# Will this change to a Trainium2 kernel pass its check?

The kernel runs 3 model parts in a row (nomic, lumina, bloom560) on the 8 cores of one Trainium2 chip. It is written with Tile and Bass and kept as a source tree under src/, which a build step joins into one file. The check builds it, runs it in the instruction-level simulator with the race detector on, and compares the outputs with a reference. The source before the change passes.

## The change

~~~diff
--- a/src/bloom560/cache.py
+++ b/src/bloom560/cache.py
@@ -39,4 +39,7 @@
         for h in range(HEADS):
             pe.transpose(env, t[h * 64 : (h + 1) * 64, c, :], env.stream.take("b.k")[:, b, h, c, :])
     pe.copy(env, "act" if b % 2 else "dve", keys(env, b), t[:])
+def spare(env):
+    k, v = (env.stream.take(n)[:].rearrange("p b h c e -> p (b h c e)") for n in ("b.k", "b.v"))
+    return [x.rearrange("p (o c) -> p o c", o=8) for x in (k[:, 0:4096], k[:, 4096:8192], v[:, 0:4096])]
 
--- a/src/bloom560/chain.py
+++ b/src/bloom560/chain.py
@@ -1,6 +1,6 @@
 from src.bloom560 import attend, ffn, norm, qkv, tokens
 from src.bloom560.config import B_A, B_M, G_A, G_M
-def steps(env, first):
+def steps(env, block):
     state = {}
     def center(x, x_bf):
         state["c"] = norm.center(env, x, x_bf)
@@ -10,9 +10,8 @@
         state["x_bf"] = ffn.project(env)
     x = lambda: env.sb("b.x")[:]
     return [
-        lambda: tokens.gate_up(env, first("gate"), first("up")),
-        lambda: tokens.partial(env, first("down")),
-        None,
+        lambda: tokens.gate_up(env, block("gate"), block("up")),
+        lambda: tokens.partial(env, block("down")),
         None,
         None,
         lambda: (tokens.finish(env), center(x(), x())),
@@ -23,7 +22,6 @@
         None,
         lambda: attend.flip(env),
         lambda: attend.values(env),
-        None,
         None,
         None,
         project,
--- a/src/bloom560/plan.py
+++ b/src/bloom560/plan.py
@@ -9,8 +9,8 @@
 def buffers():
     wide = [P, KC, B]
     return [
-        Buffer("b.k", [P, B, HEADS, C, 64], BF, L_ATT, L_FFN),
-        Buffer("b.v", [P, B, HEADS, C, 64], BF, L_ATT, L_FFN),
+        Buffer("b.k", [P, B, HEADS, C, 64], BF, L_ATT, L_OUT),
+        Buffer("b.v", [P, B, HEADS, C, 64], BF, L_ATT, L_OUT),
         Buffer("b.rows", [VECS, P], BF, L_ATT, L_FFN),
         Buffer("b.vec", [P, VECS], F32, L_ATT, L_OUT),
         Buffer("b.slope", [ROWS, 1], BF, L_ATT, L_FFN),
@@ -57,5 +57,5 @@
     wo = [Load(f"b.wo{i}", [P, 4, KC * P], BF, [(lambda t: t[:], rows_of(ins["bloom560_w_o"])[:, 4 * i : 4 * i + 4])]) for i in range(2)]
     up = Load("b.up", [P, KC, HIDDEN], BF, [(lambda t: t[:], rows_of(ins["bloom560_w_up"]))])
     down = Load("b.down", [P, HIDDEN // P, KC * P], BF, [(lambda t: t[:], rows_of(ins["bloom560_w_down"]))])
-    return [(3, wqkv), (6, wo[0]), (6, wo[1]), (7, up), (7, down)]
+    return [(2, wqkv), (3, wo[0]), (3, wo[1]), (4, up), (4, down)]
 
--- a/src/bloom560/tokens.py
+++ b/src/bloom560/tokens.py
@@ -9,7 +9,7 @@
     t = env.ps(plan.XT, [P, KC, B], F32, "b.xt")
     for k in range(KC):
         nc.tensor.transpose(t[:, k, :], x1[0:B, k * P : (k + 1) * P], ident[0:B, 0:B])
-    pe.copy(env, "act", msg[:].rearrange("p (k b) -> p k b", b=B), env.sb("l.hT")[:, :, 0:B])
+    pe.copy(env, "act", msg[:].rearrange("p (k b) -> p k b", b=B), env.sb("l.hT")[:, 0, :, 0:B])
     pe.copy(env, "act", env.sb("b.x1own")[:].rearrange("p (k b) -> p k b", b=B), t[:])
     p = "R p c -> S p R c"
     env.exchange.gather((env.sb("b.msgs")[:], msg[:], p), (env.sb("b.x1s")[:], env.sb("b.x1own")[:], p), stream="bloom")
--- a/src/common/exchange.py
+++ b/src/common/exchange.py
@@ -1,18 +1,53 @@
-from src.common.types import EVERYONE
+from concourse import mybir
+from concourse.libnrt import PhysicalAddress, get_dma_mask_from_physical, logical_to_physical_core_id
+from concourse.replica_groups import get_hbm_peer
+from src.common.types import CORES, EVERYONE
+POOL = [mybir.EngineType.Pool]
+ARMS = 256
+def core_of(arm, rank):
+    logical = arm.logical - arm.logical % CORES + rank
+    to = PhysicalAddress.from_phys(logical_to_physical_core_id(logical, arm.node_id_4, trn_type="TRN2"))
+    return to, get_dma_mask_from_physical(arm.pa.phys, to.phys)
 class Exchange:
     def __init__(self, env):
-        self.env, self.tc = env, env.tc
+        self.env, self.tc, self.serial = env, env.tc, 0
+    def _quiet(self, tile, quiet):
+        if quiet:
+            self.env.stream.hold_next(tile)
+    def _open(self, outs, stream):
+        return self.tc.collective(replica_groups=EVERYONE, shared_outs=outs, sems=1, stream=stream)
     def _send(self, moves, how, stream=None, quiet=False):
-        if quiet:
-            self.env.stream.hold_next(moves[0][0])
-        with self.tc.collective(replica_groups=EVERYONE, shared_outs=[d for d, _, _ in moves], sems=1, stream=stream) as cc:
-            (sem,) = cc.sems
+        outs = [d for d, _, _ in moves]
+        self._quiet(outs[0], quiet)
+        with self._open(outs, stream) as cc:
             total = 0
             for dst, src, pattern in moves:
-                total += cc.remote_dma_broadcast_einops(dst, src, remote_sem=sem, **{how: pattern})
-            cc.wait_inc(sem, total, acquire=[d for d, _, _ in moves])
+                total += cc.remote_dma_broadcast_einops(dst, src, remote_sem=cc.sems[0], **{how: pattern})
+            cc.wait_inc(cc.sems[0], total, acquire=outs)
     def gather(self, *moves, **how):
         self._send(moves, "repeat", **how)
     def scatter(self, *moves, **how):
         self._send(moves, "rearrange", **how)
+    def _alone(self):
+        self.serial += 1
+        return f"alone{self.serial}"
+    def swap(self, dst, src, quiet=False):
+        self._quiet(dst, quiet)
+        with self._open([dst], self._alone()) as cc:
+            for arm in self.tc.SwitchCoreId(POOL, n=ARMS // 2):
+                peer = get_hbm_peer(arm.pa)
+                cc.remote_dma(
+                    dst, src, remote_sem=cc.sems[0], pid=peer.peer_pid, routing_id=peer.peer_routing_id, dma_engine_mask=peer.peer_dma_mask
+                )
+            cc.wait_inc(cc.sems[0], 16, acquire=[dst])
+    def to_first(self, slots, src):
+        whole = [s for s in slots]
+        with self._open(whole, self._alone()) as cc:
+            for arm in self.tc.SwitchCoreId(POOL, n=ARMS):
+                rank = arm.logical % CORES
+                first, mask = core_of(arm, 0)
+                cc.remote_dma(slots[rank], src, remote_sem=cc.sems[0], pid=first.pnc, routing_id=first.rid, dma_engine_mask=mask)
+                if rank == 0:
+                    masks = [get_dma_mask_from_physical(core_of(arm, r)[0].phys, first.phys) for r in range(CORES)]
+                    cc.wait_inc(cc.sems[0], sum(m.bit_count() for m in masks), acquire=whole)
 
--- a/src/lumina/config.py
+++ b/src/lumina/config.py
@@ -2,6 +2,6 @@
 HEADS = 3
 NT, NR = 8, 8
 KC, KZ = 12, 6
-BLOCK = 512
+BLOCK, BLOCKS = 512, 4
 MODS = 6
 
--- a/src/lumina/ffn.py
+++ b/src/lumina/ffn.py
@@ -1,46 +1,48 @@
 from src.common import glu, pe
-from src.common.types import BF, F32, P
+from src.common.types import ALU, BF, F32, P
 from src.lumina import plan
-from src.lumina.config import BLOCK, HIDDEN, KC
-N = HIDDEN // BLOCK
-def product(env, b, name, role):
+from src.lumina.config import BLOCKS, D, KC
+OWN, OTHER = 0, 1
+def product(env, b, half, name, role):
     w, hT = env.stream.take(f"l.{name}{b}"), env.sb("l.hT")
-    t = env.ps(role, [P, BLOCK], F32, f"l.{name}")
-    pe.accumulate(env, t[:], [(hT[:, k, :], w[:, k, :]) for k in range(KC)])
+    t = env.ps(role, [P, 2, 2, P], F32, f"l.{name}")
+    for j in range(2):
+        at = (2 * half + j) * P
+        pe.accumulate(env, t[:, j], [(w[:, k, at : at + P], hT[:, :, k, :]) for k in range(KC)])
     return t
-def flip(env, b, hid):
-    t = env.ps(plan.HIDT, [P, 4, P], BF, "l.hidt")
-    for j in range(4):
-        pe.transpose(env, t[:, j, :], hid[:, j * P : (j + 1) * P])
-    hidT = env.arena.next("l.hidT")
-    pe.copy(env, "dve", hidT[:], t[:])
-    return hidT
-def down(env, b, hidT, y):
-    w = env.stream.take(f"l.down{b}")
-    order = [(k, j) for k in range(4) for j in range(3)] if b < N - 1 else [(k, j) for j in range(3) for k in range(4)]
+def down(env, b, hidT, whose):
+    w, y, acc = env.stream.take(f"l.down{b}"), env.ps(plan.DOWN, [P, 3, 512], F32, "l.down"), env.arena.one("l.acc", whose)
+    order = [(k, j) for k in range(4) for j in range(3)] if b < BLOCKS - 1 else [(k, j) for j in range(3) for k in range(4)]
     for k, j in order:
-        kk = 4 * b + k
-        env.nc.tensor.matmul(y[:, j, :], lhsT=hidT[:, k, :], rhs=w[:, k, j * 512 : (j + 1) * 512], start=kk == 0, stop=kk == 4 * N - 1)
+        env.nc.tensor.matmul(y[:, j, :], lhsT=hidT[:, k, whose, :], rhs=w[:, k, j * 512 : (j + 1) * 512], start=k == 0, stop=k == 3)
+    flat = y[:].rearrange("p a b -> p (a b)")
+    if b == 0:
+        pe.copy(env, "act", acc[:], flat)
+    elif b < BLOCKS - 1:
+        env.nc.vector.tensor_tensor(out=acc[:], in0=acc[:], in1=flat, op=ALU.add)
+    elif whose == OTHER:
+        env.nc.vector.tensor_tensor(out=env.sb("l.give")[:], in0=acc[:], in1=flat, op=ALU.add)
+        env.exchange.swap(env.sb("l.got")[:], env.sb("l.give")[:])
+    return y
 def run(env, beside):
-    y = env.ps(plan.DOWN, [P, 3, 512], F32, "l.down")
-    for b in range(N + 1):
-        if b < N:
-            gate = product(env, b, "gate", plan.GATE)
+    last = None
+    for b in range(BLOCKS + 1):
+        hidT = env.arena.next("l.hidT") if b < BLOCKS else None
+        for half in range(2):
+            if b < BLOCKS:
+                gate = product(env, b, half, "gate", plan.GATE)
+                beside()
+                up = product(env, b, half, "up", plan.UP)
+                glu.gated(env, hidT[:, 2 * half : 2 * half + 2], gate[:], up[:], env.arena.next("l.th")[:], env.arena.next("l.tmp")[:])
+                beside()
             if b:
-                env.stream.done(f"l.gate{b}")
-            beside()
-            up = product(env, b, "up", plan.UP)
-            if b:
-                env.stream.done(f"l.up{b}")
-            hid = env.arena.next("l.hid")
-            glu.gated(env, hid[:], gate[:], up[:], env.arena.next("l.th")[:], env.arena.next("l.tmp")[:])
-            beside()
-        if b:
-            down(env, b - 1, hidT, y)
-            if b > 1:
-                env.stream.done(f"l.down{b - 1}")
-            beside()
-        if b < N:
-            hidT = flip(env, b, hid)
+                y = down(env, b - 1, last, (OTHER, OWN)[half])
+                beside()
+        if 0 < b < BLOCKS:
+            env.stream.done(f"l.gate{b}")
+            env.stream.done(f"l.up{b}")
+        if b > 1:
+            env.stream.done(f"l.down{b - 1}")
+        last = hidT
     return y
 
--- a/src/lumina/finish.py
+++ b/src/lumina/finish.py
@@ -1,14 +1,19 @@
-from src.common.types import ALU, BF, P
+from src.common.types import ALU, CORES
 from src.lumina.config import D
 W = D // 3
-def finish(env, ff):
-    v, y, x1, mod5 = env.nc.vector, env.sb("l.y"), env.sb("l.x1"), env.stream.take("l.mod5")
+def prepare(env):
+    v, acc, mod5 = env.nc.vector, env.arena.one("l.acc", 0), env.stream.take("l.mod5")
+    v.tensor_tensor(out=acc[:], in0=acc[:], in1=env.sb("l.got")[:], op=ALU.add)
+    v.tensor_tensor(out=acc[:], in0=acc[:], in1=mod5[:], op=ALU.mult)
+    v.tensor_tensor(out=acc[:], in0=acc[:], in1=env.sb("l.x1")[:], op=ALU.add)
+def finish(env, ff, spare):
+    v, y, acc, mod5 = env.nc.vector, env.sb("l.y"), env.arena.one("l.acc", 0), env.stream.take("l.mod5")
     for j in range(3):
         cols, t = slice(j * W, (j + 1) * W), env.arena.next("l.lnf")
         v.tensor_tensor(out=t[:], in0=ff[:, j, :], in1=mod5[:, cols], op=ALU.mult)
-        v.tensor_tensor(out=y[:, cols], in0=t[:], in1=x1[:, cols], op=ALU.add)
-        a = env.stream.take(f"l.all{j}")
-        env.exchange.gather((a[:], y[:, cols], "R p c -> S p R c"))
+        v.tensor_tensor(out=y[:, cols], in0=t[:], in1=acc[:, cols], op=ALU.add)
+        a = spare[j]
+        env.exchange.to_first([a[:, r, :] for r in range(CORES)], y[:, cols])
         for h in range(2):
             out = env.outs[1][512 * h : 512 * (h + 1), cols].rearrange("(o j) c -> j o c", j=64)
             env.nc.sync.dma_start(out=out, in_=a[64 * h : 64 * h + 64])
--- a/src/lumina/mix.py
+++ b/src/lumina/mix.py
@@ -39,5 +39,6 @@
         for k in range(KC // 2):
             at = (i * KC // 2 + k) * P
             pe.transpose(env, ps[:, k, :], h[:, at : at + P])
-        pe.copy(env, "act" if i else "dve", env.sb("l.hT")[:, i * KC // 2 : (i + 1) * KC // 2, :], ps[:])
+        pe.copy(env, "act" if i else "dve", env.sb("l.hT")[:, 0, i * KC // 2 : (i + 1) * KC // 2, :], ps[:])
+    env.exchange.swap(env.sb("l.hT")[:, 1], env.sb("l.hT")[:, 0])
 
--- a/src/lumina/plan.py
+++ b/src/lumina/plan.py
@@ -4,13 +4,13 @@
 from src.common.stages import L_ATT, L_FFN, L_MIX, L_OUT, L_QKV, N_FFN, N_LOAD, N_MIX, N_OUT
 from src.common.stream import Load
 from src.common.types import BF, F32, P
-from src.lumina.config import BLOCK, D, HEADS, HIDDEN, KC, KZ, MODS, NR, NT
+from src.lumina.config import BLOCK, BLOCKS, D, HEADS, HIDDEN, KC, KZ, MODS, NR, NT
 COND, MOD, BIAS, WIDE, WARM = (7, 1, 1), (0, 1, 1), (4, 2, 1), (6, 1, 1), (5, 1, 1)
 QKV, TR0 = (0, 2, 2), (6, 1, 2)
 ATT = {"s0": ((0, 1, 3), (3, 1, 3)), "s": ((0, 1, 1), (1, 1, 1)), "st": (2, 2, 2), "pv": (6, 2, 1), "tr": (0, 1, 1), "tr0": TR0}
 MIXT = (6, 1, 2)
 PROJ, ROWT = (0, 3, 1), (3, 1, 2)
-GATE, UP, HIDT, DOWN = (0, 1, 1), (1, 1, 1), (2, 1, 1), (3, 3, 1)
+GATE, UP, DOWN = (0, 1, 1), (1, 1, 1), (2, 3, 1)
 def buffers(last):
     w = 3 * HEADS * 64
     return attention.buffers("l.", NT, NR, HEADS, L_QKV, L_ATT) + [
@@ -42,11 +42,13 @@
         Buffer("l.h", [P, D], BF, L_MIX, L_MIX),
         Buffer("l.ln", [P, D], F32, L_MIX, L_MIX),
         Buffer("l.lnf", [P, D // 3], F32, L_OUT, L_OUT, copies=2),
-        Buffer("l.hT", [P, KC, P], BF, L_MIX, L_FFN),
-        Buffer("l.hid", [P, BLOCK], BF, L_FFN, L_FFN, copies=2),
-        Buffer("l.hidT", [P, BLOCK // P, P], BF, L_FFN, L_FFN, copies=2),
-        Buffer("l.th", [P, BLOCK], BF, L_FFN, L_FFN, copies=2),
-        Buffer("l.tmp", [P, BLOCK], F32, L_FFN, L_FFN, copies=2),
+        Buffer("l.hT", [P, 2, KC, P], BF, L_ATT, L_FFN),
+        Buffer("l.hidT", [P, BLOCK // P, 2, P], BF, L_FFN, L_FFN, copies=2),
+        Buffer("l.th", [P, 2, 2, P], BF, L_FFN, L_FFN, copies=2),
+        Buffer("l.tmp", [P, 2, 2, P], F32, L_FFN, L_FFN, copies=2),
+        Buffer("l.acc", [P, D], F32, L_FFN, L_OUT, copies=2),
+        Buffer("l.give", [P, D], BF, L_FFN, L_OUT),
+        Buffer("l.got", [P, D], BF, L_ATT, L_OUT),
         Buffer("l.y", [P, D], BF, L_OUT, last),
     ]
 def chunks(w, row, n):
@@ -59,7 +61,7 @@
         parts.append((lambda t, i=i: t[:, :, i * 192 : (i + 1) * 192], chunks(ins["lumina_w_" + n], 0, KC)))
     return out + [Load("l.wqkv", [P, KC, 3 * HEADS * 64], BF, parts)]
 def block_loads(env, i):
-    at = ((env.pid + i) % (HIDDEN // BLOCK)) * BLOCK
+    at = (env.pid % 2) * (HIDDEN // 2) + ((env.pid // 2 + i) % BLOCKS) * BLOCK
     out = []
     for n in ("gate", "up"):
         src = env.ins["lumina_w_" + n][:, bass.ds(at, BLOCK)].rearrange("(k p) c -> p k c", p=P)
@@ -76,16 +78,14 @@
     flat = mods[:, :].rearrange("(m c) p -> m (c p)", m=MODS)
     wide = [(lambda t, m=m: t[:, m - 2, :], flat[m, :].partition_broadcast(P)) for m in range(2, 5)]
     wide = [Load("l.wide", [P, 3, D], BF, wide, buffer="l.wide"), Load("l.mod5", [P, D], BF, [(lambda t: t[:], flat[5, :].partition_broadcast(P))], buffer="l.mod5")]
-    blocks = [block_loads(env, i) for i in range(HIDDEN // BLOCK)]
+    blocks = [block_loads(env, i) for i in range(BLOCKS)]
     use = blocks[0][0:2] + blocks[1][0:2] + blocks[0][2:]
     for i in range(2, len(blocks)):
         use += blocks[i][0:2] + blocks[i - 1][2:]
     use += blocks[-1][2:]
     use[4:4] = cache + wide
     for i, ld in beside:
-        at = use.index(blocks[i][1])
+        at = use.index(blocks[i][0]) if i < BLOCKS else use.index(blocks[-1][2])
         use[at:at] = [ld]
     return mods, out + use
-def last_loads():
-    return [Load(f"l.all{j}", [P, 8, D // 3], BF, []) for j in range(3)]
 
--- a/src/nomic/ffn.py
+++ b/src/nomic/ffn.py
@@ -20,7 +20,8 @@
     return y
 def up_extra(env, q):
     hT, hid = env.sb("n.hxT"), env.sb("n.hidx")
-    ps = [env.ps(role, [P, 2 * N, EXTRA], F32, tag) for role, tag in ((plan.X_GATE, "n.xgate"), (plan.X_UP, "n.xup"))]
+    roles = plan.X_LATE if q else plan.X_EARLY
+    ps = [env.ps(role, [P, 2 * N, EXTRA], F32, tag) for role, tag in zip(roles, ("n.xgate", "n.xup"))]
     for b in (2 * q, 2 * q + 1):
         w = env.stream.take(f"n.gu{b}")
         for i in range(2):
--- a/src/nomic/plan.py
+++ b/src/nomic/plan.py
@@ -10,7 +10,7 @@
 PROJ_MAIN, PROJ_EXTRA, ROWT, SHARE = (0, 2, 1), (7, 1, 1), (2, 1, 1), (6, 1, 1)
 GATE, UP, DOWN_MAIN = (0, 1, 2), (2, 1, 2), (4, 2, 1)
 ZT = (6, 1, 1)
-X_GATE, X_UP, X_DOWN = (0, 1, 2), (2, 1, 2), (4, 1, 1)
+X_EARLY, X_LATE, X_DOWN = ((6, 1, 1), (7, 1, 1)), ((0, 1, 2), (2, 1, 2)), (4, 1, 1)
 WO_PAD = 1536
 def buffers():
     seg = [segments.HEIGHT, D // segments.PARTS]
@@ -37,7 +37,7 @@
         Buffer("n.hT", [P, KC, MAIN], BF, N_MIX, N_FFN),
         Buffer("n.hxT", [P, KC, EXTRA], BF, N_FFN, L_QKV),
         Buffer("n.hid", [P, HIDDEN // P, MAIN], BF, N_FFN, N_FFN),
-        Buffer("n.hidx", [P, HIDDEN // P, EXTRA], BF, N_OUT, L_QKV),
+        Buffer("n.hidx", [P, HIDDEN // P, EXTRA], BF, N_FFN, L_QKV),
         Buffer("n.th", [P, 3, MAIN], BF, N_FFN, L_QKV, copies=2),
         Buffer("n.tmp", [P, 3, MAIN], F32, N_FFN, L_QKV, copies=2),
         Buffer("n.ym", [P, D], BF, N_OUT, L_MIX),
--- a/src/schedule.py
+++ b/src/schedule.py
@@ -28,7 +28,7 @@
 from src.nomic.config import HEADS, NR, NT
 LIMIT = 206 * 1024
 BY_HAND = {mybir.EngineType.PE, mybir.EngineType.DVE, mybir.EngineType.Activation}
-RING = 112 * 1024
+RING = 96 * 1024
 def run(env):
     with ExitStack() as stack:
         buffers = consts.buffers(LAST) + small.buffers(LAST) + segments.buffers(LAST) + attention.shared(HEADS, nconfig.ROWS, lconfig.ROWS, L_ATT) + [Buffer("ring", [P, RING // 2], BF, 0, LAST)]
@@ -47,7 +47,7 @@
         fold.tables_start(env)
         make_identity(env.nc, env.sb("l.identf")[:])
         env.mods, rest = lplan.loads(env, bplan.cache_loads(ins), bplan.loads(ins))
-        loads = lplan.early_loads(ins) + nplan.loads(ins) + rest + lplan.last_loads()
+        loads = lplan.early_loads(ins) + nplan.loads(ins) + rest
         env.stream = Stream(env, loads, "ring")
         env.stream.pump()
         with env.tc.manual_schedule(engines=BY_HAND):
@@ -71,7 +71,7 @@
         beside_nomic(env, b)
     rows.main_norm(env, nffn.down(env), env.sb("n.hm")[:], env.sb("n.ym")[:], 2)
     nfinish.hand_over(env, lconfig.EPS, env.sb("l.z"))
-    for q in range(4):
+    for q in range(1, 4):
         nffn.up_extra(env, q)
     y = nffn.down_extra(env)
     pe.warm(env, nplan.WARM, 14, "n.warm")
@@ -86,6 +86,7 @@
         nmix.flip_extra(env)
     if b == 4:
         modulate.widen(env, env.mods)
+        nffn.up_extra(env, 0)
 def lumina(env):
     att = attention.Attention(env, "l.", lconfig.NT, lconfig.NR, lconfig.HEADS, lplan.ATT, env.sb("l.mix"), 4)
     lqkv.run(env, att)
@@ -102,8 +103,8 @@
     tokens.send(env)
     feed_forward(env)
 def feed_forward(env):
-    steps = [None, None] + chain.steps(env, lambda n: env.stream.take(f"l.{n}0"))
-    last_use = {3: ("l.gate0", "l.up0"), 5: ("l.down0",)}
+    steps = [None] * 3 + chain.steps(env, lambda n: env.stream.take(f"l.{n}0"))
+    last_use = {4: ("l.gate0", "l.up0"), 10: ("l.down0",)}
     made = 0
     def beside():
         nonlocal made
@@ -114,7 +115,8 @@
             made += 1
             for n in last_use.get(made, ()):
                 env.stream.done(n)
-    lfinish.finish(env, lffn.run(env, beside))
+    y = lffn.run(env, beside)
+    lfinish.finish(env, y, cache.spare(env))
     while made < len(steps):
         beside()
 
~~~

## Review

The stream decides ring placement of the loads. How does src/common/stream.py place, hold and release loads, and what do take, done and hold_next do?

~~~text
$ cat -n src/common/stream.py | sed -n '1,57p'
1	from src.common.types import size_of
2	LANES = 10
3	class Load:
4	    def __init__(self, name, shape, dtype, parts, buffer=None, pad=0):
5	        self.name, self.shape, self.dtype, self.parts, self.buffer = name, list(shape), dtype, parts, buffer
6	        self.size = -(-size_of(shape, dtype) // 64) * 64 + pad
7	def place_in_ring(loads, size):
8	    at, laps, spans = 0, [], []
9	    for ld in loads:
10	        if ld.buffer:
11	            spans.append((0, 0))
12	            laps.append((0, []))
13	            continue
14	        if at + ld.size > size:
15	            at = 0
16	        over = [i for i, (a, b) in enumerate(spans) if a < at + ld.size and at < b]
17	        spans.append((at, at + ld.size))
18	        laps.append((at, over))
19	        at += ld.size
20	    return laps
21	class Stream:
22	    def __init__(self, env, loads, ring):
23	        self.env, self.loads, self.ring = env, loads, ring
24	        self.place = place_in_ring(loads, env.arena.plan[ring].total)
25	        self.index = {ld.name: i for i, ld in enumerate(loads)}
26	        self.tiles, self.finished, self.holds, self.allowed, self.issued = {}, set(), {}, set(), 0
27	        self.sems = [env.tc.alloc_semaphore(f"stream{i}") for i in range(LANES)]
28	    def pump(self):
29	        while self.issued < len(self.loads):
30	            ld, (at, over) = self.loads[self.issued], self.place[self.issued]
31	            if (ld.buffer and ld.name not in self.allowed) or any(i not in self.finished for i in over):
32	                return
33	            t = self.env.sb(ld.buffer) if ld.buffer else self.env.arena.bytes_at(self.ring, at, ld.shape, ld.dtype)
34	            if ld.parts:
35	                self._issue(ld, t, self.sems[self.issued % LANES])
36	            self.tiles[ld.name] = t
37	            self.issued += 1
38	    def _issue(self, ld, t, sem):
39	        sp = self.env.nc.sync
40	        with self.env.tc.tile_critical(name=f"stream_{ld.name}".replace(".", "_"), done={(sem, 16 * len(ld.parts)): [t]}):
41	            if ld.name in self.holds:
42	                sp.keepalive_nop([sp.lower_ap(self.holds[ld.name])])
43	            for dst, src in ld.parts:
44	                sp.dma_start(out=dst(t), in_=src).then_inc(sem, 16)
45	    def allow(self, *names):
46	        self.allowed |= set(names)
47	        self.pump()
48	    def hold_next(self, tile):
49	        if self.issued < len(self.loads):
50	            self.holds[self.loads[self.issued].name] = tile
51	    def take(self, name):
52	        assert name in self.tiles, f"{name} is not under way: the ring is at {self.loads[self.issued].name}"
53	        return self.tiles[name]
54	    def done(self, name):
55	        self.finished.add(self.index[name])
56	        self.tiles.pop(name)
57	        self.pump()
~~~

The schedule sets the order of stages and manual engines. In which order are the stages and the side steps issued in src/schedule.py?

~~~text
$ cat -n src/schedule.py | sed -n '25,104p'
25	from src.nomic import plan as nplan
26	from src.nomic import qkv as nqkv
27	from src.nomic import rows
28	from src.nomic.config import HEADS, NR, NT
29	LIMIT = 206 * 1024
30	BY_HAND = {mybir.EngineType.PE, mybir.EngineType.DVE, mybir.EngineType.Activation}
31	RING = 112 * 1024
32	def run(env):
33	    with ExitStack() as stack:
34	        buffers = consts.buffers(LAST) + small.buffers(LAST) + segments.buffers(LAST) + attention.shared(HEADS, nconfig.ROWS, lconfig.ROWS, L_ATT) + [Buffer("ring", [P, RING // 2], BF, 0, LAST)]
35	        buffers += nplan.buffers() + lplan.buffers(LAST) + bplan.buffers()
36	        env.arena = Arena(stack, env.tc, buffers, LIMIT)
37	        env.pid = env.nc.partition_id()
38	        env.consts = Consts(env)
39	        attention.clear(env)
40	        env.exchange = Exchange(env)
41	        ins = env.ins
42	        att = attention.Attention(env, "n.", NT, NR, HEADS, nplan.ATT, env.sb("n.mix"), NT)
43	        nload.start(env)
44	        segments.start(env)
45	        modulate.start(env)
46	        nload.start_rows(env)
47	        fold.tables_start(env)
48	        make_identity(env.nc, env.sb("l.identf")[:])
49	        env.mods, rest = lplan.loads(env, bplan.cache_loads(ins), bplan.loads(ins))
50	        loads = lplan.early_loads(ins) + nplan.loads(ins) + rest + lplan.last_loads()
51	        env.stream = Stream(env, loads, "ring")
52	        env.stream.pump()
53	        with env.tc.manual_schedule(engines=BY_HAND):
54	            nomic(env, att)
55	            lumina(env)
56	def nomic(env, att):
57	    pe.warm(env, nplan.WARM, 12, "n.warm")
58	    nqkv.run(env, att)
59	    modulate.condition(env)
60	    att.run()
61	    nmix.send(env)
62	    modulate.own_part(env)
63	    fold.tables(env)
64	    fold.prepare(env)
65	    for c in range(lconfig.KZ):
66	        fold.weights(env, c)
67	    pe.warm(env, nplan.WARM, 12, "n.warm")
68	    nmix.project(env, lambda: beside_norm(env))
69	    for b in range(nffn.BLOCKS):
70	        nffn.up(env, b)
71	        beside_nomic(env, b)
72	    rows.main_norm(env, nffn.down(env), env.sb("n.hm")[:], env.sb("n.ym")[:], 2)
73	    nfinish.hand_over(env, lconfig.EPS, env.sb("l.z"))
74	    for q in range(4):
75	        nffn.up_extra(env, q)
76	    y = nffn.down_extra(env)
77	    pe.warm(env, nplan.WARM, 14, "n.warm")
78	    rows.extra_norm(env, y[:], env.sb("n.hx")[:], env.sb("n.yx")[:], 2)
79	def beside_norm(env):
80	    fold.bias(env)
81	    pe.warm(env, nplan.WARM, 6, "n.warm")
82	def beside_nomic(env, b):
83	    if b == 0:
84	        nmix.project_extra(env)
85	    if b == 2:
86	        nmix.flip_extra(env)
87	    if b == 4:
88	        modulate.widen(env, env.mods)
89	def lumina(env):
90	    att = attention.Attention(env, "l.", lconfig.NT, lconfig.NR, lconfig.HEADS, lplan.ATT, env.sb("l.mix"), 4)
91	    lqkv.run(env, att)
92	    env.stream.allow("b.k", "b.v")
93	    cache.start(env)
94	    nfinish.store(env)
95	    att.run()
96	    env.stream.allow("l.wide", "l.mod5")
97	    lmix.send(env)
98	    cache.tables(env)
99	    for b in range(16):
100	        cache.flip_keys(env, b)
101	    lmix.project(env, lambda: pe.warm(env, lplan.WARM, 26, "l.warm"))
102	    tokens.send(env)
103	    feed_forward(env)
104	def feed_forward(env):
~~~

The stream frees ring bytes once done is called. The end of feed_forward decides whether the new prepare is called and how many side steps run. What do lines 104 to 119 of src/schedule.py hold?

~~~text
$ cat -n src/schedule.py | sed -n '103,119p'
103	    feed_forward(env)
104	def feed_forward(env):
105	    steps = [None, None] + chain.steps(env, lambda n: env.stream.take(f"l.{n}0"))
106	    last_use = {3: ("l.gate0", "l.up0"), 5: ("l.down0",)}
107	    made = 0
108	    def beside():
109	        nonlocal made
110	        if made < len(steps):
111	            step = steps[made]
112	            if step:
113	                step()
114	            made += 1
115	            for n in last_use.get(made, ()):
116	                env.stream.done(n)
117	    lfinish.finish(env, lffn.run(env, beside))
118	    while made < len(steps):
119	        beside()
~~~

The diff adds a function named prepare to src/lumina/finish.py and shows no line that calls it. Which lines in the whole of src/ contain the word prepare, and which use the constants or stream names that the change drops?

~~~text
$ grep -rnE 'prepare|last_loads|l\.all|l\.hT"|X_GATE|X_UP|l\.hid"|flip\(|HIDT|getattr|globals' src
src/bloom560/tokens.py:12:    pe.copy(env, "act", msg[:].rearrange("p (k b) -> p k b", b=B), env.sb("l.hT")[:, :, 0:B])
src/bloom560/chain.py:24:        lambda: attend.flip(env),
src/bloom560/attend.py:21:def flip(env):
src/schedule.py:50:        loads = lplan.early_loads(ins) + nplan.loads(ins) + rest + lplan.last_loads()
src/schedule.py:64:    fold.prepare(env)
src/common/attention.py:27:    def flip(self, out, source, i, n, height, engine):
src/common/attention.py:35:        self.flip(self.kT, self.kv[:, :, 0 : self.heads, :], i, n, A, engine)
src/common/attention.py:37:        self.flip(self.qT, self.qn, i, n, E, engine)
src/nomic/plan.py:13:X_GATE, X_UP, X_DOWN = (0, 1, 2), (2, 1, 2), (4, 1, 1)
src/nomic/ffn.py:23:    ps = [env.ps(role, [P, 2 * N, EXTRA], F32, tag) for role, tag in ((plan.X_GATE, "n.xgate"), (plan.X_UP, "n.xup"))]
src/build.py:6:module's names by string (globals(), getattr on a module), assignments to another module's names.
src/build.py:52:            if ours and (n not in self.tree.body or getattr(n, "level", 0)):
src/build.py:85:        at = f"{path_of(self.name)}:{getattr(n, 'lineno', 0)}"
src/build.py:116:            outer = [*a.defaults, *filter(None, a.kw_defaults), *getattr(n, "decorator_list", ())]
src/build.py:117:            outer += [x for x in (*(y.annotation for y in args), getattr(n, "returns", None)) if x]
src/lumina/mix.py:42:        pe.copy(env, "act" if i else "dve", env.sb("l.hT")[:, i * KC // 2 : (i + 1) * KC // 2, :], ps[:])
src/lumina/plan.py:13:GATE, UP, HIDT, DOWN = (0, 1, 1), (1, 1, 1), (2, 1, 1), (3, 3, 1)
src/lumina/plan.py:45:        Buffer("l.hT", [P, KC, P], BF, L_MIX, L_FFN),
src/lumina/plan.py:46:        Buffer("l.hid", [P, BLOCK], BF, L_FFN, L_FFN, copies=2),
src/lumina/plan.py:89:def last_loads():
src/lumina/plan.py:90:    return [Load(f"l.all{j}", [P, 8, D // 3], BF, []) for j in range(3)]
src/lumina/fold.py:27:def prepare(env):
src/lumina/finish.py:10:        a = env.stream.take(f"l.all{j}")
src/lumina/ffn.py:7:    w, hT = env.stream.take(f"l.{name}{b}"), env.sb("l.hT")
src/lumina/ffn.py:11:def flip(env, b, hid):
src/lumina/ffn.py:12:    t = env.ps(plan.HIDT, [P, 4, P], BF, "l.hidt")
src/lumina/ffn.py:35:            hid = env.arena.next("l.hid")
src/lumina/ffn.py:44:            hidT = flip(env, b, hid)
~~~

In src/, prepare is called at src/schedule.py line 64 for fold, and no call reaches lfinish's. Which steps does src/bloom560/chain.py hold, so that reads of b.k and b.v can be placed before the finish writes them?

~~~text
$ cat -n src/bloom560/chain.py | sed -n '1,38p'
1	from src.bloom560 import attend, ffn, norm, qkv, tokens
2	from src.bloom560.config import B_A, B_M, G_A, G_M
3	def steps(env, first):
4	    state = {}
5	    def center(x, x_bf):
6	        state["c"] = norm.center(env, x, x_bf)
7	    def scale(gain, bias):
8	        norm.scale(env, env.sb("b.h")[:], *state["c"], gain, bias)
9	    def project():
10	        state["x_bf"] = ffn.project(env)
11	    x = lambda: env.sb("b.x")[:]
12	    return [
13	        lambda: tokens.gate_up(env, first("gate"), first("up")),
14	        lambda: tokens.partial(env, first("down")),
15	        None,
16	        None,
17	        None,
18	        lambda: (tokens.finish(env), center(x(), x())),
19	        lambda: scale(G_A, B_A),
20	        None,
21	        lambda: qkv.run(env),
22	        lambda: attend.weights(env),
23	        None,
24	        lambda: attend.flip(env),
25	        lambda: attend.values(env),
26	        None,
27	        None,
28	        None,
29	        project,
30	        lambda: center(env.sb("b.x1")[:], state["x_bf"]),
31	        lambda: scale(G_M, B_M),
32	        None,
33	        lambda: ffn.up(env),
34	        lambda: ffn.down(env),
35	        None,
36	        None,
37	        lambda: ffn.finish(env),
38	    ]
~~~

The ring and loads order are also still open. Which sizes and orders do the lumina loads and buffers have in src/lumina/plan.py?

~~~text
$ cat -n src/lumina/plan.py | sed -n '14,90p'
14	def buffers(last):
15	    w = 3 * HEADS * 64
16	    return attention.buffers("l.", NT, NR, HEADS, L_QKV, L_ATT) + [
17	        Buffer("l.cond", [P, 64], BF, N_LOAD, N_MIX),
18	        Buffer("l.rows", [KC, 2, P], BF, N_LOAD, N_MIX),
19	        Buffer("l.mod", [P, 9], F32, N_LOAD, N_MIX),
20	        Buffer("l.modall", [P, 8, 9], F32, N_LOAD, L_FFN),
21	        Buffer("l.identf", [P, P], F32, N_LOAD, L_MIX),
22	        Buffer("l.mod0", [P, KC], BF, N_MIX, L_QKV),
23	        Buffer("l.modrows", [MODS * KC, P], BF, N_FFN, N_FFN),
24	        Buffer("l.modf", [P, MODS * KC], F32, N_MIX, N_FFN),
25	        Buffer("l.wide", [P, 3, D], BF, L_MIX, L_MIX),
26	        Buffer("l.mod5", [P, D], BF, L_MIX, L_OUT),
27	        Buffer("l.wf", [P, KZ, w], BF, N_MIX, L_QKV),
28	        Buffer("l.brow", [1, w], BF, N_MIX, L_QKV),
29	        Buffer("l.fold", [P, w], BF, N_MIX, N_FFN, copies=2),
30	        Buffer("l.angles", [P, 2, NR, 32], BF, N_LOAD, N_FFN),
31	        Buffer("l.gains", [P, 2, 64], BF, N_LOAD, N_FFN),
32	        Buffer("l.cc", [P, NR, 2, 64], BF, N_MIX, L_QKV),
33	        Buffer("l.ss", [P, NR, 2, 64], BF, N_MIX, L_QKV),
34	        Buffer("l.z", [P, 8, KZ, P], BF, N_OUT, L_QKV),
35	        Buffer("l.raw", [P, 2, 2, HEADS, 64], BF, L_QKV, L_QKV, copies=2),
36	        Buffer("l.sq", [P, 2, 2, HEADS, 64], BF, L_QKV, L_QKV, copies=2),
37	        Buffer("l.rope", [P, 4, HEADS, 64], BF, L_QKV, L_QKV, copies=2),
38	        Buffer("l.mix", [P, NT, HEADS * 64], BF, L_ATT, L_MIX),
39	        Buffer("l.send", [P, 8, 2, P], BF, L_ATT, L_MIX),
40	        Buffer("l.recv", [P, 2, 8, P], BF, L_ATT, L_MIX),
41	        Buffer("l.x1", [P, D], F32, L_MIX, L_OUT),
42	        Buffer("l.h", [P, D], BF, L_MIX, L_MIX),
43	        Buffer("l.ln", [P, D], F32, L_MIX, L_MIX),
44	        Buffer("l.lnf", [P, D // 3], F32, L_OUT, L_OUT, copies=2),
45	        Buffer("l.hT", [P, KC, P], BF, L_MIX, L_FFN),
46	        Buffer("l.hid", [P, BLOCK], BF, L_FFN, L_FFN, copies=2),
47	        Buffer("l.hidT", [P, BLOCK // P, P], BF, L_FFN, L_FFN, copies=2),
48	        Buffer("l.th", [P, BLOCK], BF, L_FFN, L_FFN, copies=2),
49	        Buffer("l.tmp", [P, BLOCK], F32, L_FFN, L_FFN, copies=2),
50	        Buffer("l.y", [P, D], BF, L_OUT, last),
51	    ]
52	def chunks(w, row, n):
53	    return w[row : row + n * P, :].rearrange("(k p) c -> p k c", p=P)
54	def early_loads(ins):
55	    mod = ins["lumina_w_mod"]
56	    out = [Load(f"l.wmod{i}", [P, 2, 9 * P], BF, [(lambda t: t[:], chunks(mod, 2 * i * P, 2))]) for i in range(KC // 2)]
57	    parts = []
58	    for i, n in enumerate(("k", "q", "v")):
59	        parts.append((lambda t, i=i: t[:, :, i * 192 : (i + 1) * 192], chunks(ins["lumina_w_" + n], 0, KC)))
60	    return out + [Load("l.wqkv", [P, KC, 3 * HEADS * 64], BF, parts)]
61	def block_loads(env, i):
62	    at = ((env.pid + i) % (HIDDEN // BLOCK)) * BLOCK
63	    out = []
64	    for n in ("gate", "up"):
65	        src = env.ins["lumina_w_" + n][:, bass.ds(at, BLOCK)].rearrange("(k p) c -> p k c", p=P)
66	        out.append(Load(f"l.{n}{i}", [P, KC, BLOCK], BF, [(lambda t: t[:], src)]))
67	    src = env.ins["lumina_w_down"][bass.ds(at, BLOCK), :].rearrange("(k p) c -> p k c", p=P)
68	    return out + [Load(f"l.down{i}", [P, 4, D], BF, [(lambda t: t[:], src)])]
69	def loads(env, cache, beside):
70	    wo = env.ins["lumina_w_o"].rearrange("(r q) c -> q r c", q=HEADS * 64)
71	    out = []
72	    for i in range(4):
73	        two = slice(2 * i, 2 * i + 2)
74	        out.append(Load(f"l.wo{i}", [P, 2, 2, D], BF, [(lambda t: t[:, 0], wo[0:P, two]), (lambda t: t[0:64, 1], wo[P:, two])]))
75	    mods = env.nc.dram_tensor("l_mods", [MODS * KC, P], BF)
76	    flat = mods[:, :].rearrange("(m c) p -> m (c p)", m=MODS)
77	    wide = [(lambda t, m=m: t[:, m - 2, :], flat[m, :].partition_broadcast(P)) for m in range(2, 5)]
78	    wide = [Load("l.wide", [P, 3, D], BF, wide, buffer="l.wide"), Load("l.mod5", [P, D], BF, [(lambda t: t[:], flat[5, :].partition_broadcast(P))], buffer="l.mod5")]
79	    blocks = [block_loads(env, i) for i in range(HIDDEN // BLOCK)]
80	    use = blocks[0][0:2] + blocks[1][0:2] + blocks[0][2:]
81	    for i in range(2, len(blocks)):
82	        use += blocks[i][0:2] + blocks[i - 1][2:]
83	    use += blocks[-1][2:]
84	    use[4:4] = cache + wide
85	    for i, ld in beside:
86	        at = use.index(blocks[i][1])
87	        use[at:at] = [ld]
88	    return mods, out + use
89	def last_loads():
90	    return [Load(f"l.all{j}", [P, 8, D // 3], BF, []) for j in range(3)]
~~~

The bloom loads other than b.k and b.v share the ring. Which sizes do src/bloom560/plan.py lines 1 to 60 give?

~~~text
$ cat -n src/bloom560/plan.py | sed -n '1,60p'
1	from src.bloom560.config import B, C, HEADS, HIDDEN, KC, PAST, ROWS, VECS
2	from src.common.arena import Buffer
3	from src.common.stages import L_ATT, L_FFN, L_MIX, L_OUT
4	from src.common.stream import Load
5	from src.common.types import BF, F32, P
6	VEC, KFLIP = (6, 1, 1), (6, 1, 2)
7	XT, GATE, UP, DOWN, SUM, QKV = (7, 1, 1), (6, 1, 1), (7, 1, 1), (6, 1, 1), (6, 1, 1), (7, 1, 1)
8	SCORE, NEW, PT, PV, WIDE, OUT, YT = (6, 1, 1), (7, 1, 1), (7, 1, 1), (6, 1, 1), (7, 1, 1), (7, 1, 1), (7, 1, 1)
9	def buffers():
10	    wide = [P, KC, B]
11	    return [
12	        Buffer("b.k", [P, B, HEADS, C, 64], BF, L_ATT, L_FFN),
13	        Buffer("b.v", [P, B, HEADS, C, 64], BF, L_ATT, L_FFN),
14	        Buffer("b.rows", [VECS, P], BF, L_ATT, L_FFN),
15	        Buffer("b.vec", [P, VECS], F32, L_ATT, L_OUT),
16	        Buffer("b.slope", [ROWS, 1], BF, L_ATT, L_FFN),
17	        Buffer("b.alibi", [ROWS, PAST], F32, L_ATT, L_FFN),
18	        Buffer("b.sel", [ROWS, P], BF, L_ATT, L_FFN),
19	        Buffer("b.stack", [ROWS, B], BF, L_ATT, L_FFN),
20	        Buffer("b.qz", [P, B, ROWS], BF, L_ATT, L_FFN),
21	        Buffer("b.pz", [P, ROWS], BF, L_ATT, L_FFN),
22	        Buffer("b.msg", [P, 192], BF, L_MIX, L_FFN),
23	        Buffer("b.msgs", [P, 8, 192], BF, L_MIX, L_FFN),
24	        Buffer("b.x1own", [P, KC * B], F32, L_MIX, L_FFN),
25	        Buffer("b.x1s", [P, 8, KC * B], F32, L_MIX, L_FFN),
26	        Buffer("b.lhid", [P, 4, B], BF, L_FFN, L_FFN),
27	        Buffer("b.x", wide, BF, L_FFN, L_OUT),
28	        Buffer("b.f32", wide, F32, L_FFN, L_OUT, copies=6),
29	        Buffer("b.x1", wide, F32, L_FFN, L_OUT),
30	        Buffer("b.sq", wide, BF, L_FFN, L_OUT, copies=3),
31	        Buffer("b.h", wide, BF, L_FFN, L_OUT),
32	        Buffer("b.qkv", [P, 3, B], F32, L_FFN, L_FFN),
33	        Buffer("b.s", [ROWS, PAST + 1], F32, L_FFN, L_FFN, copies=2),
34	        Buffer("b.p", [ROWS, PAST + 1], BF, L_FFN, L_FFN),
35	        Buffer("b.pT", [P, C, ROWS], BF, L_FFN, L_FFN),
36	        Buffer("b.d", [ROWS, B], BF, L_FFN, L_FFN),
37	        Buffer("b.mix", [P, B], BF, L_FFN, L_FFN),
38	        Buffer("b.mixall", [P, 8, B], BF, L_FFN, L_FFN),
39	        Buffer("b.hid", [P, HIDDEN // P, B], BF, L_FFN, L_OUT),
40	        Buffer("b.part", wide, F32, L_FFN, L_OUT),
41	        Buffer("b.parts", [P, 8, KC * B], F32, L_FFN, L_OUT),
42	        Buffer("b.y", wide, BF, L_OUT, L_OUT),
43	        Buffer("b.out", [B, KC, P], BF, L_OUT, L_OUT),
44	    ]
45	def rows_of(w):
46	    return w.rearrange("(k p) c -> p k c", p=P)
47	def cache_loads(ins):
48	    out = []
49	    for n in "kv":
50	        src = ins[f"bloom560_{n}_past"].rearrange("b h (p c) e -> p b h (c e)", c=C)
51	        parts = [(lambda t, h=h: t[:, :, h].rearrange("p b c e -> p b (c e)"), src[:, :, h]) for h in range(HEADS)]
52	        out.append(Load(f"b.{n}", [P, B, HEADS, C, 64], BF, parts, buffer=f"b.{n}"))
53	    return out
54	def loads(ins):
55	    parts = [(lambda t, i=i: t[:, :, i * P : (i + 1) * P], rows_of(ins[f"bloom560_w_{n}"])) for i, n in enumerate("qkv")]
56	    wqkv = Load("b.wqkv", [P, KC, 3 * P], BF, parts)
57	    wo = [Load(f"b.wo{i}", [P, 4, KC * P], BF, [(lambda t: t[:], rows_of(ins["bloom560_w_o"])[:, 4 * i : 4 * i + 4])]) for i in range(2)]
58	    up = Load("b.up", [P, KC, HIDDEN], BF, [(lambda t: t[:], rows_of(ins["bloom560_w_up"]))])
59	    down = Load("b.down", [P, HIDDEN // P, KC * P], BF, [(lambda t: t[:], rows_of(ins["bloom560_w_down"]))])
60	    return [(3, wqkv), (6, wo[0]), (6, wo[1]), (7, up), (7, down)]
~~~

The change alters the interval of one nomic buffer, n.hidx, and the nomic loads share the ring. Which sizes and intervals does src/nomic/plan.py give?

~~~text
$ cat -n src/nomic/plan.py | sed -n '1,60p'
1	from src.common import attention, segments
2	from src.common.arena import Buffer
3	from src.common.stages import L_MIX, L_QKV, N_ATT, N_FFN, N_LOAD, N_MIX, N_OUT, N_QKV
4	from src.common.stream import Load
5	from src.common.types import BF, F32, P
6	from src.nomic.config import BLOCK, D, EXTRA, GROUPS, HEADS, HIDDEN, KC, MAIN, NR, NT, ROWS
7	QKV, XT, TR0, WARM = (0, 2, 2), (4, 1, 2), (6, 1, 2), (7, 1, 1)
8	ATT = {"s0": ((0, 1, 2), (2, 2, 2)), "s": ((0, 1, 1), (1, 2, 1)), "st": (3, 2, 2), "pv": (7, 1, 1), "tr": (0, 1, 1), "tr0": TR0}
9	MIXT = (5, 1, 2)
10	PROJ_MAIN, PROJ_EXTRA, ROWT, SHARE = (0, 2, 1), (7, 1, 1), (2, 1, 1), (6, 1, 1)
11	GATE, UP, DOWN_MAIN = (0, 1, 2), (2, 1, 2), (4, 2, 1)
12	ZT = (6, 1, 1)
13	X_GATE, X_UP, X_DOWN = (0, 1, 2), (2, 1, 2), (4, 1, 1)
14	WO_PAD = 1536
15	def buffers():
16	    seg = [segments.HEIGHT, D // segments.PARTS]
17	    return attention.buffers("n.", NT, NR, HEADS, N_QKV, N_ATT) + [
18	        Buffer("n.xin", [P, NR, D], BF, N_LOAD, N_QKV),
19	        Buffer("n.xT", [P, KC, ROWS], BF, N_LOAD, N_QKV),
20	        Buffer("n.xmain", [P, D], BF, N_LOAD, N_MIX),
21	        Buffer("n.xextra", seg, BF, N_LOAD, N_FFN),
22	        Buffer("n.cc", [P, NR, 64], BF, N_LOAD, N_QKV),
23	        Buffer("n.ss", [P, NR, 64], BF, N_LOAD, N_QKV),
24	        Buffer("n.rope", [P, HEADS, 64], BF, N_QKV, N_QKV, copies=4),
25	        Buffer("n.wqkv", [P, KC, 3 * HEADS * 64], BF, N_LOAD, N_QKV),
26	        Buffer("n.mix", [P, NT, HEADS * 64], BF, N_ATT, N_MIX),
27	        Buffer("n.sendm", [P, 8, 2, 64], BF, N_ATT, N_MIX),
28	        Buffer("n.sendx", [P, 8, 2, 16], BF, N_ATT, N_MIX),
29	        Buffer("n.recvm", [P, 2, 8, 64], BF, N_LOAD, N_MIX),
30	        Buffer("n.recvx", [P, 2, 8, 16], BF, N_LOAD, N_FFN),
31	        Buffer("n.vec", [P, 4, D], BF, N_LOAD, N_OUT),
32	        Buffer("n.vecx", [seg[0], 4, seg[1]], BF, N_LOAD, L_QKV),
33	        Buffer("n.hm", [P, D], BF, N_MIX, N_OUT),
34	        Buffer("n.hx", seg, BF, N_FFN, L_QKV),
35	        Buffer("n.ln", [P, D], F32, N_MIX, N_OUT),
36	        Buffer("n.lnx", seg, F32, N_FFN, L_QKV),
37	        Buffer("n.hT", [P, KC, MAIN], BF, N_MIX, N_FFN),
38	        Buffer("n.hxT", [P, KC, EXTRA], BF, N_FFN, L_QKV),
39	        Buffer("n.hid", [P, HIDDEN // P, MAIN], BF, N_FFN, N_FFN),
40	        Buffer("n.hidx", [P, HIDDEN // P, EXTRA], BF, N_OUT, L_QKV),
41	        Buffer("n.th", [P, 3, MAIN], BF, N_FFN, L_QKV, copies=2),
42	        Buffer("n.tmp", [P, 3, MAIN], F32, N_FFN, L_QKV, copies=2),
43	        Buffer("n.ym", [P, D], BF, N_OUT, L_MIX),
44	        Buffer("n.yx", seg, BF, L_QKV, L_QKV),
45	        Buffer("n.z", [P, D], BF, N_OUT, N_OUT),
46	        Buffer("n.zT", [P, KC, P], BF, N_OUT, N_OUT),
47	    ]
48	def chunks(w, row, n):
49	    return w[row : row + n * P, :].rearrange("(k p) c -> p k c", p=P)
50	def loads(ins):
51	    wo = ins["nomic_w_o"].rearrange("(g r) c -> r g c", r=HEADS * 64)
52	    out = [Load("n.wo", [P, 2 * GROUPS, D], BF, [(lambda t: t[:, 0:GROUPS, :], wo[0:P]), (lambda t: t[0:64, GROUPS:, :], wo[P:])], pad=WO_PAD)]
53	    for b in range(HIDDEN // BLOCK):
54	        parts = []
55	        for i, w in enumerate(("nomic_w_gate", "nomic_w_up")):
56	            parts.append((lambda t, i=i: t[:, i], chunks(ins[w], 0, KC)[:, :, b * BLOCK : (b + 1) * BLOCK]))
57	        out.append(Load(f"n.gu{b}", [P, 2, KC, BLOCK], BF, parts))
58	    for b in range(HIDDEN // 512):
59	        out.append(Load(f"n.down{b}", [P, 4, D], BF, [(lambda t: t[:], chunks(ins["nomic_w_down"], b * 512, 4))]))
60	    return out
~~~

The intervals use stage constants and sizes from small files. Which values do the config files, the stages and the types give, so that the ring arithmetic can be made?

~~~text
$ grep -rnE '^[A-Z][A-Z_0-9, ]* = |take\(|\.done\(|allow\(' src
src/main.py:3:ALL = ("core_a", "core_b", "hbm")
src/bloom560/config.py:1:B, D, PAST, HEADS, HIDDEN, EPS = 16, 1024, 512, 2, 512, 1e-5
src/bloom560/config.py:2:KC = D // 128
src/bloom560/config.py:3:C = PAST // 128
src/bloom560/config.py:4:ROWS = B * HEADS
src/bloom560/config.py:5:G_A, B_A, B_O, G_M, B_M, B_DOWN, B_Q, B_K, B_V, B_UP, VECS = 0, 8, 16, 24, 32, 40, 48, 49, 50, 51, 55
src/bloom560/plan.py:6:VEC, KFLIP = (6, 1, 1), (6, 1, 2)
src/bloom560/plan.py:7:XT, GATE, UP, DOWN, SUM, QKV = (7, 1, 1), (6, 1, 1), (7, 1, 1), (6, 1, 1), (6, 1, 1), (7, 1, 1)
src/bloom560/plan.py:8:SCORE, NEW, PT, PV, WIDE, OUT, YT = (6, 1, 1), (7, 1, 1), (7, 1, 1), (6, 1, 1), (7, 1, 1), (7, 1, 1), (7, 1, 1)
src/bloom560/ffn.py:6:CUBE, ROOT = 0.044715, 0.7978845608028654
src/bloom560/ffn.py:11:    w = [env.stream.take(f"b.wo{i}") for i in range(2)]
src/bloom560/ffn.py:16:        env.stream.done(f"b.wo{i}")
src/bloom560/ffn.py:22:    w = env.stream.take("b.up")
src/bloom560/ffn.py:26:    env.stream.done("b.up")
src/bloom560/ffn.py:37:    w = env.stream.take("b.down")
src/bloom560/ffn.py:41:    env.stream.done("b.down")
src/bloom560/cache.py:6:ROW_VECS = ("g_a", "b_a", "b_o", "g_m", "b_m", "b_down", "b_q", "b_k", "b_v", "b_up")
src/bloom560/cache.py:35:    return env.stream.take("b.k")[:, b].rearrange("p h c e -> p (h c e)").rearrange("p (c k) -> p c k", c=C)
src/bloom560/cache.py:40:            pe.transpose(env, t[h * 64 : (h + 1) * 64, c, :], env.stream.take("b.k")[:, b, h, c, :])
src/bloom560/attend.py:28:    nc, v, pT, d, mix = env.nc, env.stream.take("b.v"), env.sb("b.pT"), env.sb("b.d"), env.sb("b.mix")
src/bloom560/qkv.py:6:    nc, h, qkv, w = env.nc, env.sb("b.h"), env.sb("b.qkv"), env.stream.take("b.wqkv")
src/bloom560/qkv.py:10:    env.stream.done("b.wqkv")
src/schedule.py:29:LIMIT = 206 * 1024
src/schedule.py:30:BY_HAND = {mybir.EngineType.PE, mybir.EngineType.DVE, mybir.EngineType.Activation}
src/schedule.py:31:RING = 112 * 1024
src/schedule.py:92:    env.stream.allow("b.k", "b.v")
src/schedule.py:96:    env.stream.allow("l.wide", "l.mod5")
src/schedule.py:105:    steps = [None, None] + chain.steps(env, lambda n: env.stream.take(f"l.{n}0"))
src/schedule.py:116:                env.stream.done(n)
src/common/stages.py:1:N_LOAD, N_QKV, N_ATT, N_MIX, N_FFN, N_OUT, L_QKV, L_ATT, L_MIX, L_FFN, L_OUT = range(11)
src/common/stages.py:2:LAST = L_OUT
src/common/arena.py:4:ALIGN = 64
src/common/stream.py:2:LANES = 10
src/common/stream.py:45:    def allow(self, *names):
src/common/stream.py:51:    def take(self, name):
src/common/small.py:3:WIDTH = 48
src/common/attention.py:6:E = 64
src/common/attention.py:7:A = E + 1
src/common/attention.py:8:LAG = 2
src/common/types.py:2:P = 128
(114 lines in all)
~~~

After the change the step list in feed_forward has 26 entries (three Nones and the 23 of the chain) with values at index 14, and 24 side calls come before the finish. Which sizes does the nomic config give, and where does nomic take and release a ring load?

~~~text
$ grep -rnE 'take\(|done\(|^(D|HEADS|HIDDEN|BLOCK|BLOCKS|GROUPS|KC|MAIN|EXTRA|N|NT|B|EPS|P|BANK|W|HEIGHT|PARTS)\b.*=' src/nomic
src/nomic/mix.py:22:    wo, hm = env.stream.take("n.wo"), env.sb("n.hm")
src/nomic/mix.py:33:    wo, hx = env.stream.take("n.wo"), env.sb("n.hx")
src/nomic/mix.py:36:    env.stream.done("n.wo")
src/nomic/config.py:2:HEADS, GROUPS = 3, 4
src/nomic/config.py:3:MAIN, EXTRA = 128, 32
src/nomic/config.py:4:NT, NR = 5, 10
src/nomic/config.py:5:KC = D // 128
src/nomic/config.py:6:BLOCK = 384
src/nomic/finish.py:6:W = D // segments.PARTS
src/nomic/ffn.py:5:BLOCKS, N = HIDDEN // BLOCK, BLOCK // P
src/nomic/ffn.py:7:    hT, hid, w = env.sb("n.hT"), env.sb("n.hid"), env.stream.take(f"n.gu{b}")
src/nomic/ffn.py:17:        w = env.stream.take(f"n.down{k // 4}")
src/nomic/ffn.py:25:        w = env.stream.take(f"n.gu{b}")
src/nomic/ffn.py:30:        env.stream.done(f"n.gu{b}")
src/nomic/ffn.py:37:    w = [env.stream.take(f"n.down{b}") for b in range(n // 4)]
src/nomic/ffn.py:40:        env.stream.done(f"n.down{b}")
~~~

Which lumina lines take or release a ring load, and which sizes does its config give?

~~~text
$ grep -rnE 'take\(|done\(|HIDDEN.*=|swap|sb\("l.hT|beside\(\)' src/lumina
src/lumina/mix.py:17:    nc, r, wide = env.nc, env.sb("l.recv"), env.stream.take("l.wide")
src/lumina/mix.py:20:        w = env.stream.take(f"l.wo{i}")
src/lumina/mix.py:26:        env.stream.done(f"l.wo{i}")
src/lumina/mix.py:36:    beside()
src/lumina/mix.py:42:        pe.copy(env, "act" if i else "dve", env.sb("l.hT")[:, i * KC // 2 : (i + 1) * KC // 2, :], ps[:])
src/lumina/config.py:1:ROWS, D, HIDDEN, EPS = 1024, 1536, 4096, 1e-6
src/lumina/modulate.py:25:        w = env.stream.take(f"l.wmod{k // 2}")
src/lumina/modulate.py:30:            env.stream.done(f"l.wmod{k // 2}")
src/lumina/fold.py:32:    w, row, mod0 = env.stream.take("l.wqkv"), env.sb("l.brow"), env.sb("l.mod0")
src/lumina/fold.py:39:    env.stream.done("l.wqkv")
src/lumina/fold.py:41:    v, w, wf, scale, t = env.nc.vector, env.stream.take("l.wqkv"), env.sb("l.wf"), column(env, 1), env.arena.next("l.fold")
src/lumina/finish.py:5:    v, y, x1, mod5 = env.nc.vector, env.sb("l.y"), env.sb("l.x1"), env.stream.take("l.mod5")
src/lumina/finish.py:10:        a = env.stream.take(f"l.all{j}")
src/lumina/ffn.py:7:    w, hT = env.stream.take(f"l.{name}{b}"), env.sb("l.hT")
src/lumina/ffn.py:19:    w = env.stream.take(f"l.down{b}")
src/lumina/ffn.py:30:                env.stream.done(f"l.gate{b}")
src/lumina/ffn.py:31:            beside()
src/lumina/ffn.py:34:                env.stream.done(f"l.up{b}")
src/lumina/ffn.py:37:            beside()
src/lumina/ffn.py:41:                env.stream.done(f"l.down{b - 1}")
src/lumina/ffn.py:42:            beside()
~~~

With sizes read, the 98304-byte ring places every load and each is issued before its take. The finish is the last hazard in question. What do the present lines of src/lumina/finish.py compute from ff, mod5 and x1, so that the effect of the uncalled prepare can be worked through?

~~~text
$ cat -n src/lumina/finish.py | sed -n '1,14p'
1	from src.common.types import ALU, BF, P
2	from src.lumina.config import D
3	W = D // 3
4	def finish(env, ff):
5	    v, y, x1, mod5 = env.nc.vector, env.sb("l.y"), env.sb("l.x1"), env.stream.take("l.mod5")
6	    for j in range(3):
7	        cols, t = slice(j * W, (j + 1) * W), env.arena.next("l.lnf")
8	        v.tensor_tensor(out=t[:], in0=ff[:, j, :], in1=mod5[:, cols], op=ALU.mult)
9	        v.tensor_tensor(out=y[:, cols], in0=t[:], in1=x1[:, cols], op=ALU.add)
10	        a = env.stream.take(f"l.all{j}")
11	        env.exchange.gather((a[:], y[:, cols], "R p c -> S p R c"))
12	        for h in range(2):
13	            out = env.outs[1][512 * h : 512 * (h + 1), cols].rearrange("(o j) c -> j o c", j=64)
14	            env.nc.sync.dma_start(out=out, in_=a[64 * h : 64 * h + 64])
~~~

src/lumina/finish.py shows that the old finish added x1 in three slices of columns; the changed one adds l.acc instead, and the added prepare has no caller in src/ or in the diff. The SBUF total stays open. Does the changed kernel finish with wrong values?

## Verdict

1. The change splits the lumina hidden dimension over core pairs. Each core swaps hT and a partial sum. The finish then computes ff*mod5 + l.acc[0].
2. Before, src/lumina/finish.py lines 8 and 9 computed ff*mod5 + x1. Now adding l.got, multiplying by mod5 and adding x1 lie in finish.prepare. The grep of src/ shows one call of prepare, fold.prepare at src/schedule.py line 64; the diff adds none. The output lacks x1 and the peer's share, and l.acc (blocks 0 to 2) is not scaled by mod5. This fires.
3. Ring of 98304 bytes: b.up takes 90112 to 98304, b.down 0 to 8192, l.down3 8192 to 20480. n.down3 to n.down5 need n.gu0 and n.gu1, which up_extra(0) frees at b == 4. No take comes too early.
4. Spare bytes: values is step index 14, and 24 side calls precede the finish, so its reads of b.v are issued before to_first.
5. Banks: lumina uses 0 to 4 in the feed-forward, bloom560 6 and 7.
6. Open: the SBUF packing within 206 KB was not computed in full, and stores by cores other than 0 were not followed. Both likely do not fire first. Step 2 weighs most.

Forecast: wrong values.

## The check

~~~text
tile_stack_nomic_lumina_bloom560.py: 43 modules, 1547 lines
Relative error of output 0 in the simulator: 3.608e-03
Relative error of output 1 in the simulator: 1.081e+00
Relative error of output 2 in the simulator: 5.831e-03
E   AssertionError: relative error 1.081007e+00 > 2e-2 in output 1
E   assert 1.081006598283688 < 0.02
1 failed
~~~

## Finding the cause

The run answered that the kernel finishes with wrong values: output 1 is off by 1.081e+00, while outputs 0 and 2 are within 2e-2. The cause read earlier is the uncalled prepare. Does one call of it between the feed-forward and the finish bring output 1 within the limit?

The message names output 1 with relative error 1.081e+00; outputs 0 and 2 pass. The changed lfinish.finish computes ff*mod5 + l.acc[0] and no longer reads l.x1. The three operations that turn l.acc[0] into (acc + l.got)*mod5 + l.x1 stand in lfinish.prepare, which the change adds and nothing calls. So when finish runs, l.acc[0] holds the core's own unscaled sum of blocks 0 to 2, with neither the peer's partial sum that the swap delivered nor the residual x1. In src/lumina/ffn.py the swap into l.got is issued after the OTHER product of the last block, before the OWN product, so a call after lffn.run leaves the transfer time to run beside the last matrix products. The changed feed_forward in src/schedule.py still goes straight from lffn.run to lfinish.finish, without the call that the moved addition now needs.

~~~diff
--- a/src/schedule.py
+++ b/src/schedule.py
@@ -116,6 +116,7 @@
             for n in last_use.get(made, ()):
                 env.stream.done(n)
     y = lffn.run(env, beside)
+    lfinish.prepare(env)
     lfinish.finish(env, y, cache.spare(env))
     while made < len(steps):
         beside()
~~~

The kernel likely builds and passes. Output 1 should fall well under 2e-2, since l.acc[0] then holds the peer's share, the mod5 scale and x1 before finish reads it. Outputs 0 and 2 should stay near 3.6e-03 and 5.8e-03.

~~~text
tile_stack_nomic_lumina_bloom560.py: 43 modules, 1548 lines
Relative error of output 0 in the simulator: 3.608e-03
Relative error of output 1 in the simulator: 4.293e-03
Relative error of output 2 in the simulator: 5.831e-03
1 passed
~~~

## Why

Before the change, finish in src/lumina/finish.py added l.x1 itself. The change moved that addition into a new function, prepare, behind two new steps on copy 0 of l.acc: adding l.got and multiplying by l.mod5. Nothing called this prepare, so finish added to ff*mod5 an l.acc without the peer's share, the scale and x1. Output 1 had relative error 1.081e+00; outputs 0 and 2 passed. With lfinish.prepare(env) between lffn.run and lfinish.finish in src/schedule.py, output 1 fell to 4.293e-03 and the check passed. The two runs do not separate the effects of the three missing operations.

In these versions, output 1 was right where x1 was added in finish or in a prepare that was called, and wrong where the function that added it had no caller.

Read before the verdict: src/common/stream.py:1-57, src/schedule.py:25-104, src/schedule.py:103-119, src/bloom560/chain.py:1-38, src/lumina/plan.py:14-90, src/bloom560/plan.py:1-60, src/nomic/plan.py:1-60, src/lumina/finish.py:1-14.
